# Will this change to a Trainium2 kernel pass its check?

The kernel runs 3 model parts in a row (opt350, modernb, gemma1b) on the 8 cores of one Trainium2 chip. It is written with Tile and Bass and kept as a source tree under src/, which a build step joins into one file. The check builds it, runs it in the instruction-level simulator with the race detector on, and compares the outputs with a reference. The source before the change passes.

## The change

~~~diff
--- a/src/common/arena.py
+++ b/src/common/arena.py
@@ -73,6 +73,7 @@
         self.phase_of, self.now, self.lane = phase_of, 0, "main"
         self.tiles, self.consts, self.turns, self.traced = {}, {}, {}, set()
         self.bank_turn, self.unread, self.held, self.bank_count = 0, set(), set(), {}
+        self.fast_turn = 4
         self.before = {b.name: [q.name for q in bufs if self.shares(b, q) and phase_of[q.dies] <= phase_of[b.born] and q.dies != b.born] for b in bufs}
     def shares(self, b, q):
         at, to = self.offsets[b.name], self.offsets[q.name]
@@ -115,9 +116,11 @@
             ("main", "any"): "main", ("main", "x2"): "mix", ("side", "any"): "main", ("side", "x2"): "main",
         }.get((self.lane, tag), tag)
         if tag not in ("main", "borrowed"):
-            at = {"fast": 4 + self.turns.get("fast", 0), "turn": 6, "mix": 7}[tag]
+            at = {"fast": self.fast_turn, "turn": 6, "mix": 7}[tag]
             if tag == "fast":
-                self.turns["fast"] = 5 - at
+                at = 9 - at if at in self.held else at
+                assert at not in self.held, "both banks of the fast lane are held"
+                self.fast_turn = 9 - at
             return self.bank_at(at, shape, dtype)
         return self.bank_at(self.take(1), shape, dtype)
     def next_bank(self, count=1):
--- a/src/common/lanes.py
+++ b/src/common/lanes.py
@@ -7,7 +7,7 @@
     time: float
 FLIGHT = 7
 FLIGHT_MAIN = 9
-FLIGHTS = {"o_mix0": 5.0, "o_gather0": 7.0, "o_mix1": 7.0, "o_ffn0": 7.0, "o_gather1": 8.0, "m_keys0": 9.0, "o_ffn1": 7.0, "m_ffnf": 6.0, "g_qkv": 6.0, "m_share": 6.0, "g_swap": 7.0}
+FLIGHTS = {"o_mix0": 5.0, "o_gather0": 7.0, "o_mix1": 7.0, "o_ffn0": 7.0, "o_gather1": 8.0, "m_keys0": 9.0, "o_ffn1": 7.0, "m_ffnf": 6.0, "g_qkv": 6.0, "m_share": 6.0, "g_swap": 6.0}
 SOON = -0.5
 WARM_MOST = 6
 LEAD = 1.5
@@ -48,7 +48,7 @@
                 if key in kw:
                     self.meter.arena.was_read(kw[key].tensor.name)
             if self.name != "gpsimd" and self.meter.section is None:
-                self.meter.last_made = made
+                self.meter.last_of[self.meter.arena.lane] = made
                 if self.name == "tensor":
                     self.meter.last_pe = made
             return made
@@ -58,7 +58,7 @@
         self.real, self.arena = nc, arena
         self.busy = dict.fromkeys(("tensor", "vector", "scalar", "gpsimd"), 0.0)
         self.engines = {name: Engine(self, name, getattr(nc, name)) for name in self.busy}
-        self.ready, self.last, self.last_pe, self.last_made, self.section = 0.0, None, None, None, None
+        self.ready, self.last, self.last_pe, self.last_of, self.section = 0.0, None, None, {}, None
     def __getattr__(self, name):
         return self.engines[name] if name in self.engines else getattr(self.real, name)
     def spend(self, engine, us):
--- a/src/common/stream.py
+++ b/src/common/stream.py
@@ -36,7 +36,7 @@
         arena = self.ctx.arena
         for name in self.behind.get(exchange, "").split():
             here, arena.now = arena.now, arena.phase_of[arena.bufs[name].born]
-            self.load(name, self.queue.pop(name)(), after=self.ctx.nc.last_made)
+            self.load(name, self.queue.pop(name)(), after=self.ctx.nc.last_of[arena.lane])
             arena.now = here
     def need(self, *names):
         assert not any(name in self.queue for name in names), f"{names} are needed before schedule.LOADS starts them"
--- a/src/gemma1b/attention.py
+++ b/src/gemma1b/attention.py
@@ -75,15 +75,5 @@
         if i % 6 == 5:
             yield FREE
     yield
-    m = A("g_m")
-    nc.vector.tensor_scalar(out=m[:], in0=out[:], scalar1=rec[:64], scalar2=None, op0=ALU.mult)
-    yield
-    ps = A.bank([128, 2, 64], BF16)
-    for c in range(2):
-        nc.tensor.transpose(ps[:, c], m[:, c * 128 : (c + 1) * 128], ctx.consts.ident[:64, :64])
-    yield
-    mixT = A.work("g_mixT", [128, HEADS, 2, SEQ], BF16, bufs=1)
-    nc.vector.tensor_copy(out=mixT[:], in_=ps[:].rearrange("p c (b j) -> p j c b", b=SEQ)[:, :HEADS])
-    ctx.g["mixT"] = mixT
-    yield
+    nc.vector.tensor_scalar(out=A("g_m")[:], in0=out[:], scalar1=rec[:64], scalar2=None, op0=ALU.mult)
 
--- a/src/gemma1b/ffn.py
+++ b/src/gemma1b/ffn.py
@@ -1,22 +1,29 @@
-from src.common.base import ALU, BF16
+from src.common.base import ACT, ALU, BF16
 from src.common.gelu import gelu_times, load_table
 from src.common.lanes import SENT
-from src.gemma1b.config import FC, FT, KC
+from src.gemma1b.config import FC, FT, HEADS, KC, SEQ, TOK
 from src.gemma1b.tiled import matmul_tiled, row_rstd, transposed, zero_bank
 def exchange_mix(ctx):
-    mixT, mixR = ctx.g["mixT"], ctx.arena("g_mixR")
-    stat = ctx.arena("g_mixS")
-    ctx.nc.real.gpsimd.memset(stat[:], 0.0)
-    ctx.g["y"] = zero_bank(ctx)
-    ctx.exchange.send("g_mix", mixR[:].rearrange("p r k b -> p r (k b)"), mixT[:].rearrange("p j c b -> p (j c b)"), gather="R p f -> S p R f")
+    m, mixR = ctx.arena("g_m"), ctx.arena("g_mixR")
+    for b in range(SEQ):
+        ctx.exchange.send("g_mix", mixR[32 * b : 32 * b + 32], m[32 * b : 32 * b + HEADS], gather="R j c -> S (R j) c")
     ctx.exchange.arrive("g_mix")
+    ctx.nc.real.gpsimd.memset(ctx.arena("g_mixS")[:], 0.0)
+    ctx.g["y"] = ctx.arena.hold(zero_bank(ctx))
     yield SENT
 def project(ctx):
     yield ctx.stream.need("g_wo")
     nc, A = ctx.nc, ctx.arena
     mixR = A("g_mixR")
+    ps = A.bank([128, 2, 64], BF16)
+    for c in range(2):
+        nc.tensor.transpose(ps[:, c], mixR[:, c * 128 : (c + 1) * 128], ctx.consts.ident[:64, :64])
+    yield
     stat = A("g_mixS")
-    nc.vector.tensor_copy(out=stat[:, :, :16].rearrange("p k (r b) -> p k r b", b=2), in_=mixR[:].rearrange("p r k b -> p k r b"))
+    out = stat[:, :, :TOK].rearrange("p (j c) (r b) -> p c j r b", c=2, b=SEQ)
+    source = ps[:].rearrange("p c (b r j) -> p c j r b", b=SEQ, j=HEADS)
+    nc.vector.tensor_copy(out=out[:, 0], in_=source[:, 0])
+    nc.scalar.activation(out=out[:, 1], in_=source[:, 1], func=ACT.Copy)
     yield
     y, wo = ctx.g["y"], A("g_wo")
     matmul_tiled(ctx, y, lambda j, at, width: [(stat[:, k], wo[:, k, at : at + width]) for k in range(8)])
@@ -26,6 +33,7 @@
     x4 = A("g_x4")
     nc.vector.scalar_tensor_tensor(out=y[:], in0=y[:], scalar=rstd[0], in1=ctx.g["g_a2"][:], op0=ALU.mult, op1=ALU.mult)
     nc.vector.tensor_tensor(out=x4[:], in0=y[:], in1=A("g_x")[:], op=ALU.add)
+    A.free(y)
     yield
 def up(ctx):
     yield ctx.stream.need("g_wgate", "g_wup")
--- a/src/gemma1b/plan.py
+++ b/src/gemma1b/plan.py
@@ -14,7 +14,7 @@
     Buf("g_wgate", (128, KC, FH), BF16, "g_load_o", "g_up", over="g_k"),
     Buf("g_wo", (128, 8, D), BF16, "g_load_w", "g_proj"),
     Buf("g_wdown", (FC, 8, D), BF16, "g_load_d", "g_down", over="m_wq m_wk"),
-    Buf("g_wup", (128, KC, FH), BF16, "g_load_o", "g_up"),
+    Buf("g_wup", (128, KC, FH), BF16, "g_load_u", "g_up"),
     Buf("g_vectors", (6, 128), BF16, "o_load", "g_tables"),
     Buf("g_gain_rows", (4, D), BF16, "o_load", "g_tables"),
     Buf("g_p", (128, 1152), BF16, "g_scores", "g_mix"),
@@ -28,8 +28,8 @@
     Buf("g_vwide", (TOK, SEQ, 8, HD // 8), BF16, "g_in", "g_rope"),
     Buf("g_vn", (1, SEQ, HD), BF16, "g_in", "g_mix"),
     Buf("g_pT", (128, 9, 128), BF16, "g_mix", "g_mix"),
-    Buf("g_m", (64, HD), BF16, "g_mix", "g_mix"),
-    Buf("g_mixR", (128, 8, 8, 2), BF16, "switch", "g_proj"),
+    Buf("g_m", (64, HD), BF16, "g_mix", "g_swap"),
+    Buf("g_mixR", (64, HD), BF16, "switch", "g_proj"),
     Buf("g_mixS", (128, 8, 32), BF16, "g_swap", "g_proj"),
     Buf("g_gelu", (128, FT), F32, "g_up", "g_up"),
     Buf("g_hid", (128, FT), BF16, "g_up", "g_up"),
--- a/src/schedule.py
+++ b/src/schedule.py
@@ -31,7 +31,7 @@
     ("m_load_a", "o_proj0 o_gather0 o_ffn0", "o_xT1 gains0 windows o_qkv1 ropes o_attn1", ""),
     ("m_load_f g_load_k", "o_sum0 m_norm0 m_qkv0 m_keys0", "o_attn1b o_mix1 gains1 o_proj1 o_gather1", "g_tables"),
     ("g_load_w", "m_attnf m_projf m_ffnf m_sumf g_in", "o_ffn1 o_sum1", ""),
-    ("", "g_qkv g_rope", "room o_y00 switch", "g_keys"),
+    ("g_load_u", "g_qkv g_rope", "room o_y00 switch", "g_keys"),
     ("g_load_o", "g_scores g_mix", "m_norm1 m_qkv1 room2", ""),
     ("g_load_d", "g_swap g_proj", "m_keys1 o_y01", ""),
     ("", "g_up g_down g_out", "m_attn1 m_proj1 m_share m_ffn m_sum", "m_proj0"),
@@ -44,7 +44,7 @@
     "g_swap": "switch", "g_up": "m_qkv1", "m_attn1": "m_keys0", "m_proj0": "attended0",
     "m_share": "m_proj0",
 }
-FASTER = {"g_up": "m_attn1", "m_sum": "g_out", "o_sum0": "o_proj1"}
+FASTER = {"g_up": "m_attn1", "o_sum0": "o_proj1"}
 REQUIRES = {name: f"{NEEDS.get(name, '')} {FASTER.get(name, '')}" for name in {**NEEDS, **FASTER}}
 TURNS = {"o_ffn0": ("o_attn1b", "o_mix1")}
 LOADS = {
~~~

## Review

The change alters the fast-lane bank turn, the g_mix exchange, the plan of g_m, g_mixR and g_wup, and the schedule. src/common/arena.py holds the bank and buffer logic that it edits. How do its lines from 80 on hand out a PSUM bank, hold it and free it?

~~~text
$ cat -n src/common/arena.py | sed -n '80,149p'
80	    def can_make(self, name):
81	        return all(self.bufs[q].dies in self.traced for q in self.before[name])
82	    def can_start(self, stage):
83	        return all(self.can_make(b.name) for b in self.bufs.values() if b.born == stage and b.name not in self.tiles)
84	    def blockers(self, stage):
85	        return {b.name: [q for q in self.before[b.name] if self.bufs[q].dies not in self.traced] for b in self.bufs.values() if b.born == stage and not self.can_make(b.name)}
86	    def open(self, stack):
87	        tc = self.tc
88	        self.pool = stack.enter_context(tc.tile_pool(name="plan", bufs=1))
89	        self.small = stack.enter_context(tc.tile_pool(name="work", bufs=2))
90	        self.banks = stack.enter_context(tc.tile_pool(name="banks", bufs=1, space=bass.MemoryType.PSUM))
91	    def __call__(self, name):
92	        b = self.bufs[name]
93	        lo, hi = self.phase_of[b.born], self.phase_of[b.dies]
94	        assert lo <= self.now <= hi, f"{name} lives in phases {lo}..{hi} ({b.born}..{b.dies}), used in {self.now}"
95	        if name not in self.tiles:
96	            busy = [q for q in self.before[name] if self.bufs[q].dies not in self.traced]
97	            assert not busy, f"{name} lies on bytes of {busy}, which are still in use"
98	            self.tiles[name] = self.pool.tile(list(b.shape), b.dtype, name=name, offset=self.offsets[name])
99	        return self.tiles[name]
100	    def slot(self, name):
101	        n = self.turns[name] = self.turns.get(name, -1) + 1
102	        t = self(name)
103	        return t[:, n % t.shape[1]]
104	    def work(self, name, shape, dtype, bufs=2):
105	        name = f"{name}_{self.lane}"
106	        return self.small.tile(list(shape), dtype, name=name, tag=name, bufs=bufs)
107	    def const(self, value):
108	        if value not in self.consts:
109	            t = self.consts[value] = self.small.tile([128, 1], F32, name=f"const{len(self.consts)}", bufs=1)
110	            self.tc.nc.gpsimd.memset(t[:], value)
111	        return self.consts[value]
112	    def bank(self, shape, dtype=F32, tag="any"):
113	        tag = {
114	            ("fast", "any"): "fast", ("fast", "mix"): "fast", ("fast", "x2"): "turn",
115	            ("main", "any"): "main", ("main", "x2"): "mix", ("side", "any"): "main", ("side", "x2"): "main",
116	        }.get((self.lane, tag), tag)
117	        if tag not in ("main", "borrowed"):
118	            at = {"fast": 4 + self.turns.get("fast", 0), "turn": 6, "mix": 7}[tag]
119	            if tag == "fast":
120	                self.turns["fast"] = 5 - at
121	            return self.bank_at(at, shape, dtype)
122	        return self.bank_at(self.take(1), shape, dtype)
123	    def next_bank(self, count=1):
124	        turns = [(self.bank_turn + k) % MAIN_BANKS for k in range(MAIN_BANKS)]
125	        free = lambda at: at % count == 0 and not {at, at + count - 1} & (self.unread | self.held)
126	        return next(filter(free, turns), None)
127	    def take(self, count):
128	        at = self.next_bank(count)
129	        assert at is not None, f"no bank is free: {self.unread} are not read yet, {self.held} are held"
130	        self.bank_turn = (at + count) % MAIN_BANKS
131	        self.unread |= {at, at + count - 1}
132	        self.bank_count[at] = count
133	        return at
134	    def idle_bank(self):
135	        at = self.next_bank()
136	        return None if at is None else self.bank_at(at, [128, BANK_F32], F32)
137	    def bank_pair(self):
138	        return self.bank_at(self.take(2), [128, 2 * BANK_F32], F32)
139	    def was_read(self, name):
140	        if name.startswith("bank"):
141	            at = int(name[4:].split("_")[0])
142	            self.unread -= {at, at + self.bank_count.get(at, 1) - 1}
143	    def hold(self, tile):
144	        self.held.add(int(tile[:].tensor.name[4:].split("_")[0]))
145	        return tile
146	    def free(self, tile):
147	        self.held.remove(int(tile[:].tensor.name[4:].split("_")[0]))
148	    def bank_at(self, at, shape, dtype):
149	        return self.banks.tile(list(shape), dtype, name=f"bank{at}", offset=at * BANK_F32 * 4)
~~~

Arena lines 112 to 149 show fast-lane tiles of tags any and mix alternating between banks 4 and 5 at fixed offsets, and hold and free keep a set of bank numbers taken from the tiles' names; the pool's guard on reuse was not shown. Hazards to settle: the held bank meeting another fast tile, g_mixR, g_m or g_wup bytes shared, and two sends under one g_mix arrival. How does the exchange count and wait?

~~~text
$ cat -n src/common/exchange.py | sed -n '1,33p'
1	from concourse import mybir
2	from concourse.libnrt import CoreAddress, get_dma_mask_from_physical, logical_to_physical_core_id
3	from src.common.base import CORES, GROUPS
4	CORES_OF_NODE = 128
5	class Exchange:
6	    def __init__(self, ctx, names, outs):
7	        self.tc, self.names, self.sent, self.stream = ctx.tc, names, {}, ctx.stream
8	        self.outs = outs
9	    def open(self, stack):
10	        outs = [out for out in self.outs]
11	        self.cc = stack.enter_context(self.tc.collective(replica_groups=GROUPS, shared_outs=outs, sems=len(self.names)))
12	        self.sems = dict(zip(self.names, self.cc.sems))
13	    def send(self, name, out, in_, *, gather=None, scatter=None, sizes=None):
14	        inc = self.cc.remote_dma_broadcast_einops(out, in_, remote_sem=self.sems[name], repeat=gather, rearrange=scatter, sizes=sizes)
15	        total, outs = self.sent.get(name, (0, []))
16	        self.sent[name] = (total + inc, outs + [out])
17	    def collect(self, name, parts):
18	        sem, tc = self.sems[name], self.tc
19	        for arm in tc.SwitchCoreId([mybir.EngineType.Pool], n=CORES_OF_NODE):
20	            rank = arm.logical % CORES
21	            root = logical_to_physical_core_id(arm.logical - rank, arm.node_id_4)
22	            to = CoreAddress.from_physical(root)
23	            mask = get_dma_mask_from_physical(arm.pa.phys, root)
24	            for slot, in_ in parts:
25	                self.cc.remote_dma(slot(rank), in_, remote_sem=sem, pid=to.pnc, routing_id=to.rid, dma_engine_mask=mask)
26	            if rank == 0:
27	                senders = (logical_to_physical_core_id(arm.logical + r, arm.node_id_4) for r in range(CORES))
28	                total = sum(get_dma_mask_from_physical(sender, root).bit_count() for sender in senders)
29	                self.cc.wait_inc(sem, total * len(parts), acquire=[slot(r) for slot, _ in parts for r in range(CORES)])
30	    def arrive(self, name):
31	        total, outs = self.sent.pop(name)
32	        self.cc.wait_inc(self.sems[name], total, acquire=outs)
33	        self.stream.sent(name)
~~~

Exchange lines 13 to 33 show send adding its increment and its out to a list per name, and arrive waiting for the summed total with both outs as acquire, then telling the stream. The g_mix sends now write two partition blocks with a repeat. The other hazards listed so far stay open. What phases, needs, loads and lanes does src/schedule.py set for the g_ stages that the change reorders?

~~~text
$ cat -n src/schedule.py | sed -n '18,97p'
18	from src.modernb import keys as m_keys
19	from src.modernb import load as m_load
20	from src.modernb import plan as m_plan
21	from src.modernb import qkv as m_qkv
22	from src.modernb import tables as m_tables
23	from src.modernb.config import FAST, SET0, SET1
24	from src.opt350 import attention, ffn, finish, load, proj, qkv
25	from src.opt350 import plan as opt_plan
26	from src.opt350.config import BLOCKS
27	B0, B1 = BLOCKS
28	PHASES = [
29	    ("o_load", "", "", ""),
30	    ("", "", "o_qkv0 o_attn0", ""),
31	    ("m_load_a", "o_proj0 o_gather0 o_ffn0", "o_xT1 gains0 windows o_qkv1 ropes o_attn1", ""),
32	    ("m_load_f g_load_k", "o_sum0 m_norm0 m_qkv0 m_keys0", "o_attn1b o_mix1 gains1 o_proj1 o_gather1", "g_tables"),
33	    ("g_load_w", "m_attnf m_projf m_ffnf m_sumf g_in", "o_ffn1 o_sum1", ""),
34	    ("", "g_qkv g_rope", "room o_y00 switch", "g_keys"),
35	    ("g_load_o", "g_scores g_mix", "m_norm1 m_qkv1 room2", ""),
36	    ("g_load_d", "g_swap g_proj", "m_keys1 o_y01", ""),
37	    ("", "g_up g_down g_out", "m_attn1 m_proj1 m_share m_ffn m_sum", "m_proj0"),
38	    ("", "", "m_out", ""),
39	]
40	PHASE_OF = {name: i for i, row in enumerate(PHASES) for names in row for name in names.split()}
41	NEEDS = {
42	    "o_gather0": "gains0", "m_norm0": "windows ropes", "o_y00": "m_ffnf", "g_scores": "g_keys", "switch": "m_ffnf o_ffn1",
43	    "g_qkv": "g_tables switch", "g_keys": "m_keys0", "m_keys1": "switch g_keys",
44	    "g_swap": "switch", "g_up": "m_qkv1", "m_attn1": "m_keys0", "m_proj0": "attended0",
45	    "m_share": "m_proj0",
46	}
47	FASTER = {"g_up": "m_attn1", "m_sum": "g_out", "o_sum0": "o_proj1"}
48	REQUIRES = {name: f"{NEEDS.get(name, '')} {FASTER.get(name, '')}" for name in {**NEEDS, **FASTER}}
49	TURNS = {"o_ffn0": ("o_attn1b", "o_mix1")}
50	LOADS = {
51	    "o_x100": "m_wq m_wk", "o_mix1": "m_wv", "o_part0": "m_wo", "o_x111": "m_wgate m_wup m_wdown g_wqkv",
52	    "m_keys0": "g_k", "m_partf": "g_v g_wo", "m_keys1": "g_wgate g_wdown g_wup",
53	}
54	def stages(ctx):
55	    attend1, attend1b, attend1c = attention.in_parts(ctx, B1)
56	    return {
57	        "o_qkv0": lambda: [ctx.consts.products(), qkv.transpose_x(ctx, B0), ctx.consts.more_products(), qkv.qkv(ctx, B0, ctx.columns.turn)],
58	        "o_attn0": lambda: [attention.attend(ctx, B0.tiles), proj.exchange_mix(ctx, B0)],
59	        "gains0": lambda: [load.early_gains(ctx, B0)],
60	        "gains1": lambda: [load.early_gains(ctx, B1)],
61	        "o_xT1": lambda: [qkv.transpose_x(ctx, B1)],
62	        "windows": lambda: [m_tables.windows(ctx)],
63	        "ropes": lambda: [m_tables.ropes(ctx)],
64	        "g_tables": lambda: [g_load.constants(ctx)],
65	        "o_qkv1": lambda: [qkv.qkv(ctx, B1)],
66	        "o_proj0": lambda: [proj.project(ctx, B0)],
67	        "o_gather0": lambda: [proj.gather_x1(ctx, B0)],
68	        "o_ffn0": lambda: [ffn.up(ctx, B0), ffn.down(ctx, B0)],
69	        "o_attn1": lambda: [attend1()],
70	        "o_attn1b": lambda: [attend1b()],
71	        "o_sum0": lambda: [finish.gains(ctx, B0), finish.finish(ctx, B0)],
72	        "o_mix1": lambda: [attend1c(), proj.exchange_mix(ctx, B1)],
73	        "m_norm0": lambda: [m_keys.send_fast_rows(ctx), m_qkv.norm(ctx, SET0)],
74	        "m_qkv0": lambda: [m_qkv.qkv(ctx, SET0)],
75	        "m_keys0": lambda: [m_keys.exchange(ctx, SET0)],
76	        "o_proj1": lambda: [proj.project(ctx, B1)],
77	        "o_gather1": lambda: [proj.gather_x1(ctx, B1)],
78	        "m_attnf": lambda: [m_attention.attend_fast(ctx)],
79	        "m_projf": lambda: [m_ffn.project(ctx, FAST)],
80	        "m_ffnf": lambda: [m_ffn.fast_ffn(ctx)],
81	        "m_sumf": lambda: [m_ffn.fast_sum(ctx)],
82	        "g_in": lambda: [g_qkv.take_input(ctx)],
83	        "g_keys": lambda: [g_load.transpose_keys(ctx)],
84	        "g_qkv": lambda: [g_qkv.qkv(ctx)],
85	        "g_rope": lambda: [g_qkv.rope(ctx)],
86	        "o_ffn1": lambda: [ffn.up(ctx, B1), ffn.down(ctx, B1)],
87	        "g_scores": lambda: [g_attention.scores(ctx), g_attention.softmax(ctx)],
88	        "g_mix": lambda: [g_attention.mix(ctx)],
89	        "g_swap": lambda: [g_ffn.exchange_mix(ctx)],
90	        "o_sum1": lambda: [finish.gains(ctx, B1), finish.finish(ctx, B1)],
91	        "m_norm1": lambda: [m_qkv.norm(ctx, SET1)],
92	        "room": lambda: [room()],
93	        "room2": lambda: [room()],
94	        "o_y00": lambda: [finish.send_y0(ctx, B0), finish.store_y0(ctx, B0)],
95	        "o_y01": lambda: [finish.send_y0(ctx, B1), finish.store_y0(ctx, B1)],
96	        "m_qkv1": lambda: [m_qkv.qkv(ctx, SET1)],
97	        "m_keys1": lambda: [m_keys.exchange(ctx, SET1)],
~~~

Lines 28 to 53 of src/schedule.py show g_swap in phase 7 and g_wup loaded behind m_keys1; the lanes' own order was not shown. How do the rest of the lines, 98 to 170, drive the lanes, the loads and the exchanges from those tables?

~~~text
$ cat -n src/schedule.py | sed -n '98,170p'
98	        "g_proj": lambda: [g_ffn.project(ctx)],
99	        "g_up": lambda: [g_ffn.up(ctx)],
100	        "g_down": lambda: [g_ffn.down(ctx), g_finish.gather(ctx)],
101	        "g_out": lambda: [g_finish.finish(ctx)],
102	        "m_attn1": lambda: [m_attention.attend(ctx, (SET0, SET1))],
103	        "switch": lambda: [switch(ctx)],
104	        "m_proj0": lambda: [m_ffn.project(ctx, SET0)],
105	        "m_share": lambda: [m_ffn.share(ctx)],
106	        "m_ffn": lambda: [m_ffn.ffn(ctx)],
107	        "m_sum": lambda: [m_ffn.sum_up(ctx)],
108	        "m_proj1": lambda: [m_ffn.project(ctx, SET1)],
109	        "m_out": lambda: [m_finish.send_y1(ctx, SET0), m_finish.send_y1(ctx, SET1), m_finish.store_y1(ctx)],
110	    }
111	def opt_exchanges(ctx):
112	    A, ctx.y0 = ctx.arena, finish.y0_buffers(ctx)
113	    outs = [A(f"o_{n}{b.i}")[:] for n in ("mixR", "partR") for b in BLOCKS] + [A(name)[:] for b in BLOCKS for name in b.pieces]
114	    outs += [A(n)[:] for n in ("m_all0", "m_vall0", "m_yall", "m_partRf")]
115	    names = ["o_mix0", "o_x100", "o_part0", "m_keys0", "o_mix1", "o_x110", "o_x111", "o_part1", "m_partf", "y00"]
116	    return Exchange(ctx, names, outs + [ctx.y0[0][:, :]])
117	def last_exchanges(ctx):
118	    A, ctx.y1 = ctx.arena, m_finish.y1_buffer(ctx)
119	    ctx.nc.real.gpsimd.memset(A("g_parts")[:], 0.0)
120	    outs = [A(n)[:] for n in ("m_all1", "m_vall1", "g_rows", "g_mixR", "g_parts", "m_h2R0", "m_h2R1", "m_partR")] + [ctx.y0[1][:, :], ctx.y1[:, :]]
121	    return Exchange(ctx, ["g_qkv", "g_mix", "m_keys1", "g_parts", "m_share", "m_part", "y01", "y10", "y11"], outs)
122	START = 17.2
123	def room():
124	    yield FREE
125	def switch(ctx):
126	    ctx.collective.close()
127	    ctx.exchange = last_exchanges(ctx)
128	    ctx.exchange.open(ctx.collective)
129	    yield FREE
130	def first_loads(ctx):
131	    ctx.consts = Consts(ctx)
132	    load.load_x(ctx)
133	    ctx.nc.scalar.preload_act_table_set("natural_log_exp_and_others")
134	    load.load_rest_of_x(ctx)
135	    load.load_rows(ctx)
136	    load.load_wo(ctx)
137	    ctx.consts.core_number()
138	    for b in BLOCKS:
139	        load.load_own(ctx, b)
140	    m_tables.load_rope(ctx)
141	    load.load_ffn(ctx)
142	    g_load.load_vectors(ctx)
143	    m_tables.picks(ctx)
144	    m_tables.gaps(ctx)
145	    m_load.queue(ctx)
146	    g_load.queue(ctx)
147	def run(tc, ins, outs, stack):
148	    arena = Arena(tc, opt_plan.BUFS + m_plan.BUFS + g_plan.BUFS, PHASE_OF)
149	    arena.open(stack)
150	    ctx = SimpleNamespace(tc=tc, nc=Meter(tc.nc, arena), ins=ins, outs=outs, arena=arena, m={})
151	    ctx.stream, ctx.lanes = Stream(ctx, LOADS), Lanes(ctx)
152	    ctx.pipeline = [Steps(ctx), Pipeline(ctx, "main")]
153	    make = stages(ctx)
154	    order = lambda lane: [(name, whole(make[name])) for row in PHASES for name in row[lane].split()]
155	    with ordered(tc), ExitStack() as ctx.collective:
156	        first_loads(ctx)
157	        arena.traced |= {"o_load"}
158	        arena.now = PHASE_OF["o_qkv0"]
159	        ctx.exchange = opt_exchanges(ctx)
160	        ctx.exchange.open(ctx.collective)
161	        main = order(2)
162	        start, main = main[:2], main[2:]
163	        ctx.lanes.run({"fast": [], "main": start, "side": []}, REQUIRES)
164	        ctx.lanes.at_least(START)
165	        ctx.lanes.ready["fast"] = START + FLIGHTS["o_mix0"]
166	        ctx.lanes.run({"fast": order(1), "main": main, "side": order(3)}, REQUIRES, TURNS)
167	        assert not ctx.stream.queue, list(ctx.stream.queue)
168	def whole(make):
169	    for gen in make():
170	        yield from gen
~~~

Lines 117 to 128 of src/schedule.py show g_mixR declared as a shared output of the collective opened at switch. The change holds y's bank in src/gemma1b/ffn.py, which calls into src/gemma1b/tiled.py. Which banks do zero_bank, matmul_tiled, row_rstd and transposed take, and what do they return?

~~~text
$ cat -n src/gemma1b/tiled.py | sed -n '1,42p'
1	from src.common.base import ACT, BF16, F32
2	from src.common.norms import rsqrt
3	from src.gemma1b.config import D, EPS, SPLIT, WIDE
4	def row_rstd(ctx, src, out):
5	    nc, A = ctx.nc, ctx.arena
6	    junk = A("g_junk")
7	    part = A.work("g_ss", [128, 1], F32)
8	    nc.scalar.activation(out=junk[:], in_=src, func=ACT.Square, accum_out=part[:])
9	    yield
10	    ps = A.bank([128, 1])
11	    nc.tensor.matmul(out=ps[:], lhsT=ctx.consts.same[32][:], rhs=part[:], start=True, stop=True)
12	    yield
13	    out.append(rsqrt(nc, A, ps[:], 128, EPS, scale=1.0 / D))
14	    yield
15	def transposed(ctx, h, name):
16	    nc, A = ctx.nc, ctx.arena
17	    hT = A(name)
18	    ps = A.bank([128, 3, 128], BF16)
19	    for c in range(3):
20	        nc.tensor.transpose(ps[:, c], h[:, c * 128 : (c + 1) * 128], ctx.consts.ident[:])
21	    yield
22	    nc.vector.tensor_copy(out=hT[:, 0:3], in_=ps[:, :, 0:32])
23	    rest = ps[:, 0:2, 32:128].rearrange("p c (j t) -> p j c t", t=32)
24	    nc.scalar.activation(out=hT[:, 3:9].rearrange("p (j c) t -> p j c t", c=2), in_=rest, func=ACT.Copy)
25	    yield
26	def zero_bank(ctx, shape=(128, WIDE)):
27	    ps = ctx.arena.bank(list(shape))
28	    ctx.nc.vector.memset(ps[:], 0.0)
29	    return ps
30	def matmul_tiled(ctx, ps, pairs_of):
31	    todo = [pairs_of(j, at, width) for j, (at, width) in enumerate(SPLIT)]
32	    n = len(todo[0])
33	    for i in range(n):
34	        for j, (_, width) in enumerate(SPLIT):
35	            lhsT, rhs = todo[j][i]
36	            out = ps[32 * j : 32 * j + lhsT_cols(lhsT), :width]
37	            ctx.nc.tensor.matmul(out=out, lhsT=lhsT, rhs=rhs, start=i == 0, stop=i == n - 1, tile_position=(0, 32 * j))
38	def lhsT_cols(ap):
39	    n = 1
40	    for size in ap.shape[1:]:
41	        n *= size
42	    return n
~~~

The diff of src/gemma1b/ffn.py and the lines of src/gemma1b/tiled.py show y taken by zero_bank through vector memset, then row_rstd taking another fast bank. Which sends of src/modernb gather into partitions with repeat, and from what sources?

~~~text
$ grep -rnE 'exchange\.(send|arrive|collect)|\.hold\(|\.free\(|gather=' src/modernb
src/modernb/finish.py:8:    ctx.exchange.collect(f"y1{s.name}", [(slot(j), y[32 * j : 32 * j + own]) for j in range(ROWS.ranges)])
src/modernb/ffn.py:21:        A.hold(x2)
src/modernb/ffn.py:55:    ctx.exchange.send("m_partf", A("m_partRf")[:], A("m_partf")[:], gather="R p c -> S p R c")
src/modernb/ffn.py:56:    ctx.exchange.arrive("m_partf")
src/modernb/ffn.py:69:        ctx.exchange.send("m_share", A(f"m_h2R{s.name}")[:], A(f"m_h2T{s.name}")[:], gather="R p k t -> S p R k t")
src/modernb/ffn.py:70:    ctx.exchange.arrive("m_share")
src/modernb/ffn.py:91:    ctx.exchange.send("m_part", A("m_partR")[:], part[:], scatter="R (S r) g c -> S (R r) g c", sizes=dict(S=8))
src/modernb/ffn.py:92:    ctx.exchange.arrive("m_part")
src/modernb/qkv.py:36:    held = s.block == 1 and A.hold(qk)
src/modernb/qkv.py:57:    held and A.free(held)
src/modernb/keys.py:10:    ctx.exchange.send("m_keys0", A("m_yall")[:], out[:], gather="R v c -> S (R v) c")
src/modernb/keys.py:13:    A, send, v = ctx.arena, ctx.exchange.send, ctx.arena(f"m_v{s.name}")
src/modernb/keys.py:15:        send("m_keys0", A("m_vall0")[:], v[:], gather="R t c -> S (R t) c")
src/modernb/keys.py:18:        send("m_keys1", A("m_vall1")[:, h], v[16 * h : 16 * h + 16], gather="R t c -> S (R t) c")
src/modernb/keys.py:22:    ctx.exchange.send(name, ctx.arena(f"m_all{s.name}")[:], flat, gather="R p f -> S p R f")
src/modernb/keys.py:23:    ctx.exchange.arrive(name)
~~~

The grep shows gathers into partitions in src/modernb/keys.py lines 10 to 18, from out[:] and v[:] at lines 10 and 15 and from a partition slice at line 18, and a hold of x2 at src/modernb/ffn.py line 21 with no free of x2 in that folder. Can x2 be a held fast bank that the new assert or the swap of banks meets?

~~~text
$ cat -n src/modernb/ffn.py | sed -n '1,60p'
1	from src.common.base import ALU
2	from src.common.gelu import gelu_times, load_table
3	from src.common.lanes import FREE, SENT
4	from src.common.pe import accumulate, copy
5	from src.common.tiled import accumulate_tiled, normalize, row_stats, transpose_rows
6	from src.modernb.config import EPS, FAST, HC, KC, ROWS, SET0, SET1
7	def residual(ctx, s):
8	    A = ctx.arena
9	    if s.block is None:
10	        return lambda j: (ctx.consts.ident[:16, :32], A("m_yall")[:16, ROWS.cols(j)])
11	    y, pick = A(f"o_y{s.block}"), ctx.m["pick"][s.name]
12	    if s.block == 0:
13	        return lambda j: (pick[:, j], y[:])
14	    return lambda j: (pick[:, j // 2], y[:, 256 * (j % 2) : 256 * (j % 2) + 256])
15	def project(ctx, s):
16	    yield ctx.stream.need("m_wo")
17	    nc, A, n = ctx.nc, ctx.arena, s.name
18	    mixT, wo = A(f"m_mixT{n}"), A("m_wo")
19	    x2 = s.x2 = A.bank([96, 256], tag="x2")
20	    if s is SET0:
21	        A.hold(x2)
22	    accumulate_tiled(nc, ROWS, x2, [residual(ctx, s)] + [lambda j, k=k: (mixT[:, k], wo[:, k, ROWS.cols(j)]) for k in range(KC)])
23	    yield
24	    stats = []
25	    yield from row_stats(ctx, [(slice(0, 96), x2[:])], ROWS.m, EPS, stats)
26	    hat, (mean, rstd) = A(f"m_hat2{n}"), stats
27	    normalize(nc, hat[:], x2[:], mean[:96], rstd[:96])
28	    yield
29	    ps = transpose_rows(ctx, hat, 2)
30	    yield
31	    rows = 32 if s is FAST else s.own
32	    g = ctx.columns("modernb_g_m").rearrange("p (j c) -> p j c", c=2).unsqueeze(3).to_broadcast([128, 3, 2, rows])
33	    out = A(f"m_h2T{n}")[:].rearrange("p (j c) t -> p j c t", c=2)
34	    nc.vector.tensor_tensor(out=out, in0=ps[:].rearrange("p c (j t) -> p j c t", t=32)[:, :, :, :rows], in1=g, op=ALU.mult)
35	    yield
36	def hidden(ctx, n, rhs, cols, more=False):
37	    nc, A, banks = ctx.nc, ctx.arena, []
38	    for name in ("gate", "up"):
39	        w, ps = A(f"m_w{name}"), A.bank([HC, 2, cols])
40	        for half in range(2):
41	            accumulate(nc, ps[:, half], [(w[:, k, HC * half : HC * half + HC], rhs(k)) for k in range(KC)])
42	        banks.append(ps)
43	    gelu_times(ctx, A(f"m_hidT{n}")[:], banks[0][:], banks[1][:], A(f"m_gelu{n}")[:], more)
44	def fast_ffn(ctx):
45	    yield ctx.stream.need("m_wgate", "m_wup", "m_wdown")
46	    nc, A = ctx.nc, ctx.arena
47	    h2T, wd = A("m_h2Tf"), A("m_wdown")
48	    load_table(ctx)
49	    hidden(ctx, "f", lambda k: h2T[:, k], 32)
50	    yield
51	    ps, hidT = A.bank([96, 256]), A("m_hidTf")
52	    accumulate_tiled(nc, ROWS, ps, [lambda j, c=c: (hidT[:, c], wd[:, c, ROWS.cols(j)]) for c in range(2)])
53	    yield
54	    nc.vector.tensor_copy(out=A("m_partf")[:], in_=ps[:])
55	    ctx.exchange.send("m_partf", A("m_partRf")[:], A("m_partf")[:], gather="R p c -> S p R c")
56	    ctx.exchange.arrive("m_partf")
57	    yield SENT
58	def fast_sum(ctx):
59	    nc, A, parts = ctx.nc, ctx.arena, ctx.arena("m_partRf")
60	    x2 = FAST.x2
~~~

src/modernb/ffn.py lines 19 to 21 with src/schedule.py line 37 place the held x2 on a main bank, since m_proj0 is a side stage, so the fast assert does not meet it. How does src/common/stream.py use the instruction given as after, and on which queue does it start a load behind an exchange?

~~~text
$ cat -n src/common/stream.py | sed -n '1,43p'
1	from concourse import mybir
2	from src.common.base import P
3	from src.common.lanes import At, columns
4	RUN = 512
5	RING = 12
6	RATE = 0.26e6
7	ISSUE = 0.4
8	START = 2.0
9	def split(cols, most=RUN):
10	    return next(r for r in range(min(most, cols), 0, -1) if cols % r == 0)
11	def matrix(out, src, rows=P):
12	    cols = src.shape[1]
13	    r = split(cols)
14	    view = src.rearrange("(k p) c -> p k c", p=rows)
15	    return [(out[:, :, at : at + r], view[:, :, at : at + r]) for at in range(0, cols, r)]
16	class Stream:
17	    def __init__(self, ctx, behind):
18	        self.ctx, self.n, self.done, self.arrival, self.queue, self.behind = ctx, 0, START, {}, {}, behind
19	        self.ring = [ctx.tc.alloc_semaphore(f"stream{i}") for i in range(RING)]
20	    def load(self, name, transfers, engine=None, after=None):
21	        ctx, sem = self.ctx, self.ring[self.n % RING]
22	        self.n += 1
23	        engine = engine or ctx.nc.sync
24	        size = sum(columns(out) for out, _ in transfers) * transfers[0][0].shape[0] * 2
25	        self.done = self.arrival[name] = max(self.done, ctx.nc.busy["tensor"] + 2.0) + max(size / RATE, ISSUE * len(transfers))
26	        with ctx.tc.tile_critical(name=f"load_{name}", done={(sem, 16 * len(transfers)): [ctx.arena(name)[:]]}):
27	            if after is not None:
28	                section = ctx.tc.active_crit_inst
29	                info = mybir.DependencyInfo(mybir.DependencyClass.Sync, mybir.DependencyReason.DATA)
30	                ctx.tc.add_manual_dep(section, after.ins.name, info, reason="pace of the weight stream")
31	            for out, in_ in transfers:
32	                engine.dma_start(out=out, in_=in_).then_inc(sem, 16)
33	    def later(self, name, make):
34	        self.queue[name] = make
35	    def sent(self, exchange):
36	        arena = self.ctx.arena
37	        for name in self.behind.get(exchange, "").split():
38	            here, arena.now = arena.now, arena.phase_of[arena.bufs[name].born]
39	            self.load(name, self.queue.pop(name)(), after=self.ctx.nc.last_made)
40	            arena.now = here
41	    def need(self, *names):
42	        assert not any(name in self.queue for name in names), f"{names} are needed before schedule.LOADS starts them"
43	        return At(max(self.arrival[name] for name in names))
~~~

Stream lines 5 to 39 recycle 12 semaphores, a new hazard as after becomes older. How does src/gemma1b/attention.py write g_m, and which rows of it hold heads?

~~~text
$ cat -n src/gemma1b/attention.py | sed -n '1,80p'
1	from src.common.base import ACT, ALU, AX, BF16, F32, MASKED
2	from src.common.lanes import FREE
3	from src.common.pe import copy
4	from src.gemma1b.config import CH, HD, HEADS, SEQ
5	HALF = 9
6	WIDTH = HALF * 128
7	def scores(ctx):
8	    nc, A, kT = ctx.nc, ctx.arena, ctx.arena("g_kT")
9	    qT, knT = ctx.g["qT"], ctx.g["kT"]
10	    banks = [(0, A.bank([128, 512])), (512, A.bank([128, 512])), (1024, A.hold(A.bank([128, WIDTH - 1024], tag="borrowed")))]
11	    nc.vector.memset(banks[2][1][64:], MASKED)
12	    for lo, out in banks:
13	        for c in range(2):
14	            for u in range(2):
15	                width = min(out.shape[1], (WIDTH if u == 0 else (CH - HALF) * 128) - lo)
16	                for b in range(SEQ):
17	                    rows = slice(64 * u + 32 * b, 64 * u + 32 * b + 32)
18	                    if width > 0:
19	                        rhs = kT[:, b, c, u * WIDTH + lo : u * WIDTH + lo + width]
20	                    else:
21	                        width, rhs = 0, knT[:, c, b : b + 1]
22	                    w = max(width, 1)
23	                    nc.tensor.matmul(out=out[rows, :w], lhsT=qT[:, c, b], rhs=rhs, start=c == 0, stop=c == 1, tile_position=(0, rows.start))
24	        yield FREE
25	    ctx.g["banks"] = banks
26	    yield
27	def fold(ctx, name, src, op):
28	    nc, A = ctx.nc, ctx.arena
29	    low = A.work(f"g_{name}_low", [64, 1], F32)
30	    nc.vector.tensor_copy(out=low[:], in_=src[64:])
31	    out = A.work(f"g_{name}_fold", [128, 1], F32)
32	    nc.vector.tensor_tensor(out=out[:64], in0=src[:64], in1=low[:], op=op)
33	    nc.vector.tensor_copy(out=out[64:], in_=out[:64])
34	    return out
35	def softmax(ctx):
36	    nc, A, p, banks = ctx.nc, ctx.arena, ctx.arena("g_p"), ctx.g["banks"]
37	    tops, sums = A.work("g_tops", [128, 3], F32), A.work("g_sums", [128, 3], F32)
38	    for i, (lo, s) in enumerate(banks):
39	        nc.vector.tensor_reduce(out=tops[:, i : i + 1], in_=s[:], axis=AX, op=ALU.max)
40	    top = A.work("g_top", [128, 1], F32)
41	    nc.vector.tensor_reduce(out=top[:], in_=tops[:], axis=AX, op=ALU.max, negate=True)
42	    top = fold(ctx, "top", top, ALU.min)
43	    yield
44	    for i, (lo, s) in enumerate(banks):
45	        nc.scalar.activation(out=p[:, lo : lo + s.shape[1]], in_=s[:], func=ACT.Exp, bias=top[:], scale=1.0, accum_out=sums[:, i : i + 1])
46	    A.free(banks[2][1])
47	    yield
48	    total = A.work("g_total", [128, 1], F32)
49	    nc.vector.tensor_reduce(out=total[:], in_=sums[:], axis=AX, op=ALU.add)
50	    total = fold(ctx, "total", total, ALU.add)
51	    rec = A.work("g_rec", [128, 1], F32)
52	    nc.vector.reciprocal(out=rec[:], in_=total[:])
53	    ctx.g["rec"] = rec
54	    yield FREE
55	def mix(ctx):
56	    yield ctx.stream.need("g_v")
57	    nc, A, p, v = ctx.nc, ctx.arena, ctx.arena("g_p"), ctx.arena("g_v")
58	    rec, vn = ctx.g["rec"], ctx.g["v"]
59	    pT = A("g_pT")
60	    for first, n in ((0, 5), (5, 4)):
61	        ps = A.bank([128, n, 128], BF16)
62	        for i in range(n):
63	            nc.tensor.transpose(ps[:, i], p[:, (first + i) * 128 : (first + i + 1) * 128], ctx.consts.ident[:])
64	        yield FREE
65	        copy(ctx, pT[:, first : first + n], ps[:])
66	    yield
67	    out = A.bank([64, HD])
68	    nc.vector.memset(out[:], 0.0)
69	    for i in range(CH + 1):
70	        u, c = divmod(i, HALF)
71	        for b in range(SEQ):
72	            rows, cols = slice(32 * b, 32 * b + HEADS), slice(64 * u + 32 * b, 64 * u + 32 * b + HEADS)
73	            lhsT, rhs = (pT[:, c, cols], v[:, b, i]) if i < CH else (pT[:1, c, cols], vn[:, b])
74	            nc.tensor.matmul(out=out[rows], lhsT=lhsT, rhs=rhs, start=i == 0, stop=i == CH, tile_position=(0, 32 * b))
75	        if i % 6 == 5:
76	            yield FREE
77	    yield
78	    m = A("g_m")
79	    nc.vector.tensor_scalar(out=m[:], in0=out[:], scalar1=rec[:64], scalar2=None, op0=ALU.mult)
80	    yield
~~~

src/gemma1b/attention.py lines 67 to 79 put g_m's heads at rows 32b to 32b plus HEADS, as the new sends slice it. For the ring hazard, which page of docs documents tile_critical and its done semaphores?

~~~text
$ grep -rnE 'tile_critical.*done|done semaphore|`done`|``done``|done: .*dict|reuse.*source|source.*until.*sent|the send'"'"'s source|read its source|read their sources' docs
(library or docs, not printed)
~~~

The grep in docs pointed to docs/trainium-docs/programming-models/02-tile.md, lines 118 and 140, for critical sections with done. Does the page order a second use of one done semaphore behind the waits of its first use?

~~~text
$ cat -n docs/trainium-docs/programming-models/02-tile.md | sed -n '114,180p'
(library or docs, not printed)
~~~

Line 157 of docs/trainium-docs/programming-models/02-tile.md answers yes for a semaphore listed in done: an increment waits for the earlier section's full count. Line 174 excepts increments from other cores; the stream's loads are the core's own, which closes the ring hazard. g_wup, moved to phase 5, may overfill a phase, and its size needs the constants. What values do the config files of the three models give to the names in the shapes?

~~~text
$ grep -rnE '^[A-Z_0-9, ]+ = ' src
src/opt350/config.py:2:T, D, F = 768, 1024, 4096
src/opt350/config.py:3:HD, HEADS = 64, 2
src/opt350/config.py:4:EPS = 1e-5
src/opt350/config.py:5:TT = T // 128
src/opt350/config.py:6:KC = D // 128
src/opt350/config.py:7:FM = F // 8 // 128
src/opt350/config.py:24:BLOCKS = (Block(0, 0, 256), Block(1, 256, 512))
src/opt350/plan.py:4:SHARDS = {
src/opt350/plan.py:9:BUFS = [
src/opt350/load.py:8:ROWS = ("b_o", "b_down", "g_a", "b_a", "g_m", "b_m")
src/opt350/load.py:9:COLUMNS = ("b_q", "b_k", "b_up", "g_a", "b_a")
src/gemma1b/config.py:1:TOK, D, F = 16, 1152, 6912
src/gemma1b/config.py:2:HD, HEADS = 256, 4
src/gemma1b/config.py:3:S = 2176
src/gemma1b/config.py:4:CH = S // 128
src/gemma1b/config.py:5:EPS = 1e-6
src/gemma1b/config.py:6:KC = D // 128
src/gemma1b/config.py:7:SEQ = 2
src/gemma1b/config.py:8:SPLIT = [(0, 384), (384, 256), (640, 256), (896, 256)]
src/gemma1b/config.py:9:CHUNK0 = [0, 3, 5, 7]
src/gemma1b/config.py:10:WIDE = 384
src/gemma1b/config.py:11:QC = 4 * HD // 8
src/gemma1b/config.py:12:KVC = HD // 8
src/gemma1b/config.py:13:QKV = QC + 2 * KVC
src/gemma1b/config.py:14:FH = F // 8
src/gemma1b/config.py:15:FT = FH // 4
src/gemma1b/config.py:16:FC = FT // 2
src/gemma1b/plan.py:4:SHARDS = {
src/gemma1b/plan.py:9:BUFS = [
src/gemma1b/attention.py:5:HALF = 9
src/gemma1b/attention.py:6:WIDTH = HALF * 128
src/gemma1b/load.py:7:GAINS = ("g_a", "g_a2", "g_m", "g_m2")
src/modernb/config.py:2:T, D, F = 384, 768, 1152
src/modernb/config.py:3:HD, HEADS = 64, 12
src/modernb/config.py:4:HH = 4
src/modernb/config.py:5:EPS = 1e-5
src/modernb/config.py:6:REACH = 64
src/modernb/config.py:7:KC = D // 128
src/modernb/config.py:8:ROWS = Rows(32, D, 3)
src/modernb/config.py:9:FH = F // 8
(99 lines in all)
~~~

Phase 6 carried g_wup already, but the packing of the plan was not computed. Still open are the send of four partitions of g_m into rows from 32b, and the release of g_m as source. Does the changed kernel build, run without a race and match the reference, as the traced layout, bank and ring orders suggest?

## Verdict

1. The change sends g_m untransposed in two parts, transposes after arrival, holds y's bank, moves g_wup's birth in the plan to phase 5 with its load still behind m_keys1, paces loads per lane and lets m_sum precede g_out.
2. Values: attention.py line 72 puts heads at rows 32b+j. Row 32b+4r+j becomes stat column 2r+b of chunk 2j+c, the old layout.
3. Arrival: exchange.py lines 13 to 32 sum both increments and acquire both outs before the readers.
4. Banks: y was protected by alternation, now by hold. The transposes and row_rstd take the other fast bank in turn. The x2 that is never freed in src/modernb belongs to side stage m_proj0, on a main bank by arena.py line 115, so the assert is not met.
5. Loads: an older `after` weakens pacing, but page 02-tile.md line 157 makes an increment wait for the earlier count, so the 12-semaphore ring stays ordered.
6. Memory: g_wup adds 9*864*2 = 15552 bytes per partition in phase 5; phase 6 already carried it. g_m and g_mixR are small. Packing was not computed: open, likely fits.
7. Open: four-partition sends into rows 32b, and reuse of g_m's bytes after g_swap. keys.py line 18 sends partition slices similarly, which closes neither. These weigh most; likely both come out safe.

Forecast: passes.

## The check

~~~text
tile_stack_opt350_modernb_gemma1b.py: 39 modules, 2023 lines
Relative error of output 0 in the simulator: 4.241e-03
Relative error of output 1 in the simulator: 6.567e-03
Relative error of output 2 in the simulator: 9.398e-03
1 passed
~~~

## What the pass rests on

The check passed, so the open items on sends and packing came out safe. The choice that carries y over the exchange is the hold: without it row_rstd alternates back to y's bank. What does docs say of a pool tile placed at an offset on bytes of an older tile that is used again later?

~~~text
$ grep -rnE 'offset=|waiting for tile slot|released? (when|after|at)|last use|older tile|stale' docs/trainium-docs/programming-models/02-tile.md
(library or docs, not printed)
~~~

What do the lines of lib/concourse/tile_rust.pyi say of a tile's offset and its release?

~~~text
$ grep -rnE 'offset|releas' lib/concourse/tile_rust.pyi
(library or docs, not printed)
~~~

The docs grep pointed to docs/trainium-docs/programming-models/02-tile.md lines 29 to 65: a tile's first write waits for the last use of tiles written earlier on its bytes. Does that page say what a cycle, in which the older tile's last use needs the newer tile, leads to?

~~~text
$ cat -n docs/trainium-docs/programming-models/02-tile.md | sed -n '44,72p'
(library or docs, not printed)
~~~

Lines 48 and 62 of docs/trainium-docs/programming-models/02-tile.md answer that a newer tile's first write waits for the older tile's last use, and that the compile ends in a deadlock where one instruction has its source and its result in two tiles that share bytes; a cycle over several instructions is not named there. Does taking the hold and free of y away, and nothing else, close such a cycle between y and row_rstd's bank?

The hold keeps y's fast bank from being handed out between zero_bank in exchange_mix and the last read of y in project. Without it the fast turn gives the new transposes the other bank and row_rstd's [128, 1] tile y's own bank. That tile's matmul must wait for y's last use, the addition into g_x4, which comes after the scaling of y by rstd[0]; rstd comes from that matmul. The waits form a cycle, so Tile's scheduler should refuse the kernel at the build.

~~~diff
--- a/src/gemma1b/ffn.py
+++ b/src/gemma1b/ffn.py
@@ -9,7 +9,7 @@
         ctx.exchange.send("g_mix", mixR[32 * b : 32 * b + 32], m[32 * b : 32 * b + HEADS], gather="R j c -> S (R j) c")
     ctx.exchange.arrive("g_mix")
     ctx.nc.real.gpsimd.memset(ctx.arena("g_mixS")[:], 0.0)
-    ctx.g["y"] = ctx.arena.hold(zero_bank(ctx))
+    ctx.g["y"] = zero_bank(ctx)
     yield SENT
 def project(ctx):
     yield ctx.stream.need("g_wo")
@@ -33,7 +33,6 @@
     x4 = A("g_x4")
     nc.vector.scalar_tensor_tensor(out=y[:], in0=y[:], scalar=rstd[0], in1=ctx.g["g_a2"][:], op0=ALU.mult, op1=ALU.mult)
     nc.vector.tensor_tensor(out=x4[:], in0=y[:], in1=A("g_x")[:], op=ALU.add)
-    A.free(y)
     yield
 def up(ctx):
     yield ctx.stream.need("g_wgate", "g_wup")
~~~

Deadlock at the build: Tile's scheduler likely reports a bank tile that waits for a slot, with row_rstd's matmul in src/gemma1b/tiled.py waiting on y and y's last reader waiting on rstd; no core runs.

~~~text
tile_stack_opt350_modernb_gemma1b.py: 39 modules, 2022 lines
E   concourse.bass_interp.DeadlockException: Deadlock detected!
E   Tile bank4_2749 (needed by I-2750, InstMatmult from src/common/lanes.py:46) is waiting for a slot of tag 'offset=8192 bytes=2048 bufs=1 align_bytes=32' of pool 'banks' (bufs=1); all of that tag's slots are held by bank4_2593.
E   If the tiles on a line above must be live at the same time, raise bufs= for their tag or give some of them another tag.
E   If tiles on the same bytes must be live at the same time, give one of them other bytes, for example with offset= or a larger ring window.
Core 0 deadlocked waiting for tile slot bank4_2749 (space=PSUM, bytes=262144, tag=Some("offset=8192 bytes=2048 bufs=1 align_bytes=32_banks_101")) in I-2750
(cores stuck: [0]; every core's waits and its program are in check.log)
1 failed
~~~

## Why

In src/gemma1b/ffn.py, exchange_mix holds y's bank and project frees it after adding y into g_x4. Until then the fast lane in src/common/arena.py gives project's transposes and row_rstd the other of banks 4 and 5. That version passed.

With only the hold and free removed, the code turns project's row_rstd tile onto y's bank, while y's last use needs rstd, computed from that tile. That build deadlocked: bank4_2749, needed by a matmul, waited for the slot held by bank4_2593. The message names neither y nor row_rstd, so this pairing is likely, not shown. The runs isolate neither the g_mix sends nor the loads nor the packing.

In both passing versions project's row_rstd tile lay off y's bank, by alternation before the change and by the hold after it; in the failing one it likely lay on it.

Read before the verdict: src/common/arena.py:80-149, src/common/exchange.py:1-33, src/schedule.py:18-97, src/schedule.py:98-170, src/gemma1b/tiled.py:1-42, src/modernb/ffn.py:1-60, src/common/stream.py:1-43, src/gemma1b/attention.py:1-80, docs/trainium-docs/programming-models/02-tile.md:114-180.
